# Will this change to a Trainium2 kernel pass its check?

The kernel runs 3 model parts in a row (pe, gru, lumina) on the 8 cores of one Trainium2 chip. It is written with Tile and Bass and kept as a source tree under src/, which a build step joins into one file. The check builds it, runs it in the instruction-level simulator with the race detector on, and compares the outputs with a reference. The source before the change passes.

## The change

~~~diff
--- a/src/common/banks.py
+++ b/src/common/banks.py
@@ -31,7 +31,7 @@
     ("late", (1, 3), "gru", "gru_out", ("gate_rx", "gate_z", "shift", "angles")),
     ("norm_x", (0, 2), "gru_out", "l_in", ()),
     ("rows1_late", (5,), "gru_out", "l_in", ()),
-    ("down_last", (5,), "l_in", "l_qkv", ("rows1_late",)),
+    ("warm_nall", (5,), "l_in", "l_qkv", ("rows1_late",)),
     ("warm_in", (3,), "l_in", "l_in", ()),
     ("pack", (0, 1, 2), "l_qkv", "l_qkv", ()),
     ("mean", (3, 4), "l_qkv", "l_qkv", ()),
--- a/src/gru/layer.py
+++ b/src/gru/layer.py
@@ -21,7 +21,7 @@
         if c == 0:
             state.first(self.k, self.g, self.small, self.blank)
         self.last = mark
-def run(k, entry, start, fold, angles):
+def run(k, entry, fold, angles):
     g, late = entry.g, output.Output(k, 2, 1, banks.of("late"))
     def seed():
         k.pe.after(k.act, fold.rows)
@@ -30,7 +30,7 @@
     def beside(parts):
         return lambda: [part() for part in parts]
     fills = {3: (fold.scale, fold.scale), 4: (fold.scale, fold.scale), 5: (fold.scale, fold.keep_shift)}
-    steps.run(k, g, entry.last, {0: start, 4: beside((angles, fold.shift)), 5: seed}, fills)
+    steps.run(k, g, entry.last, {4: beside((angles, fold.shift)), 5: seed}, fills)
     tables.use(k, tables.ATTENTION)
     return g, late
 class Early:
--- a/src/lumina/attention.py
+++ b/src/lumina/attention.py
@@ -3,7 +3,7 @@
 from src.lumina.config import HEADS, SCALE, TILES, TOKENS
 BANKS_MAX, BANKS_ROW, BANKS_SCORE, BANKS_OUT, BANKS_TURN = (banks.of(n) for n in ("l_max", "l_row", "l_score", "l_out", "l_turn"))
 EACH = 65
-def run(k, turns, v, beside, spare):
+def run(k, turns, v, beside):
     nc, sb = k.nc, k.sb
     maxima, rows, probs, divided = {}, {}, {}, {}
     turns[2].hold(k.pe)
@@ -29,12 +29,10 @@
     row(1)
     score(0)
     row(2)
-    spare()
-    spared = k.dve.n
     score(1)
     score(2)
     for h in range(HEADS):
-        k.pe.after(k.dve, spared if h == HEADS - 1 else maxima[h])
+        k.pe.after(k.dve, maxima[h])
         beside(h)
         out = sb.bank(BANKS_OUT[h])[:, 0 : TILES * EACH].rearrange("p (t e) -> p t e", e=EACH)
         for t in range(TILES):
--- a/src/lumina/layer.py
+++ b/src/lumina/layer.py
@@ -2,16 +2,10 @@
 def prefetch_early(k):
     for key, out, in_ in load.output_weights(k):
         k.stream.push(key, out, in_, [(k.pe, k.up_done[7])])
-class Late:
-    def __init__(self, k):
-        self.k, self.free, self.loads = k, [(k.pe, k.down_done)], load.mlp_weights(k)
-    def beside(self):
-        for key, pieces in self.loads[:-1]:
-            self.k.stream.pieces(key, pieces, self.free, 4)
-    def behind(self):
-        self.k.x.off(self.k.sp, "nall")
-        for key, pieces in self.loads[-1:]:
-            self.k.stream.pieces(key, pieces, self.free)
+def prefetch_late(k):
+    k.x.off(k.sp, "nall")
+    for key, pieces in load.mlp_weights(k):
+        k.stream.pieces(key, pieces, [(k.pe, k.down_done)])
 class Angles:
     def __init__(self, k):
         self.batch, self.mark = enter.load_angles(k), None
@@ -19,8 +13,8 @@
         self.turn = enter.spread_angles(k, self.batch)
     def make(self):
         self.mark = self.turn()
-def weigh_heads(k, turns, v, early, spare):
-    mixed = attention.run(k, turns, v, early.seed, spare)
+def weigh_heads(k, turns, v, early):
+    mixed = attention.run(k, turns, v, early.seed)
     output.partials(k, mixed)
     return mixed
 def middle(k, x, idle, fill):
--- a/src/lumina/mlp.py
+++ b/src/lumina/mlp.py
@@ -32,8 +32,8 @@
     nc, sb = k.nc, k.sb
     hid, half = {}, INPUT_PARTS[0].stop
     root = sb.l_rsall[:, :, :].rearrange("p r t -> p (r t)")
-    k.act.after(k.dve, shifted)
-    k.dve.after(k.dve, shifted)
+    for line in (k.pe, k.act, k.dve):
+        line.after(k.dve, shifted)
     def products(w, ps, j, chunks):
         for c in chunks:
             inst = nc.tensor.matmul(ps, lhsT=w[:, c, j * P : (j + 1) * P], rhs=sb.l_h2all[:, :, c], start=(c == 0), stop=(c == KC - 1), skip_group_check=True)
--- a/src/lumina/project.py
+++ b/src/lumina/project.py
@@ -68,8 +68,8 @@
     turns[0] = turn(k, 0, marks[0])
     turns[1] = turn(k, 1, marks[1])
     keep_values(k, 0, v0)
-    fill(6)
+    fill(2)
     turns[2] = turn(k, 2, marks[2])
-    fill(6)
+    fill(2)
     return turns, keep_values(k, 1, v1)
 
--- a/src/pe/layer.py
+++ b/src/pe/layer.py
@@ -66,7 +66,6 @@
     attention.run(k, projected, s, after_maxes, columns, keep)
     (own, first_tokens), read = own, read[-1]
     k.x.off(k.sp, "mix2")
-    k.stream.each(down_last, 2, 8)
     h2, parts = output.run(k, s, own.mark, first_tokens, lambda i, ready: mlp.first_part(k, i, ready), lambda mark, cols: mlp.move_residual(k, mark, cols))
     mod.send(k, read, [h2])
     act = mlp.up(k, h2, parts)
@@ -76,6 +75,7 @@
         k.x.off(line, "mix2")
     gru_layer.prefetch(k, lumina_load.projection_weights(k))
     lumina_layer.prefetch_early(k)
+    k.stream.each(down_last, 3, 2)
     k.gains = mod.gains(k)
     entry = gru_layer.Entry(k, gru_layer.small_loads(k, [(k.pe, k.up_done[0])]))
     angles = lumina_layer.Angles(k)
--- a/src/schedule.py
+++ b/src/schedule.py
@@ -23,10 +23,9 @@
         y, entry, angles = pe.run(k)
         angles.spread(k)
         ones, folded, y0_rows = enter.blank(k), fold.Fold(k), mlp.RowsOf(k, y, banks.of("rows0"))
-        weights = lumina.Late(k)
-        g, late = gru.run(k, entry, weights.beside, folded, angles.make)
+        g, late = gru.run(k, entry, folded, angles.make)
         x, free = enter.norm_and_send(k, g, late, lambda: y0_rows.turn(range(3)))
-        weights.behind()
+        lumina.prefetch_late(k)
         folded.scale()
         folded.weights()
         last = rows_of(k, sb.l_xT[:, 0:6], (k.dve, x), banks.of("rows1_late"), sb.g_y1[:, 1], k.act)
@@ -35,40 +34,41 @@
         for line, mark in free:
             k.pe.after(line, mark)
         project.seed(k, folded, (0,))
-        seventh = mlp.LateChunk(k, 7, banks.of("down_last"), [(k.act, last)])
-        seventh.some(20)
+        k.pe.after(k.act, last)
+        warm(k, banks.of("warm_nall"), 6)
         k.pe.after(k.act, narrow)
         project.seed(k, folded, (1,))
         blanked = enter.blank_rows(k)
         k.x.arrived(k.pool, "nall")
         wide_rows, narrow_rows = (0, sb.pe_y0n[:, 0, 0:768], (k.act, wide)), (8, sb.pe_y0n[0:32, 1, 0:768], (k.act, narrow))
         k.x.to_first([y0.pieces(k, wide_rows, narrow_rows), y1.pieces(k, (4, sb.g_y1[0:32, 1], (k.act, last)))])
-        turns, v = project.run(k, folded, angles.mark, ones, seventh.some)
+        turns, v = project.run(k, folded, angles.mark, ones, lambda count: warm(k, banks.of("warm_nall"), count))
         early, shifted, early_rows = gru.Early(k, g), [], []
         k.pe.after(k.pool, blanked)
-        mixed = lumina.weigh_heads(k, turns, v, early, lambda: mlp.output_chunk(k, y, 7, seventh.ps, seventh.mark))
-        sixth = mlp.LateChunk(k, 6, banks.of("down_late"), [mixed[2]])
+        mixed = lumina.weigh_heads(k, turns, v, early)
         def send_early():
             free = (k.act, k.act.n), (k.dve, k.dve.n)
             early.make()
             early.keep()
-            sixth.some(8)
+            late_sums(7, mixed[2])
             mark = early.rows()
             shifted.extend(mlp_of_lumina.shift_rows(k, free))
             k.pe.after(*mark)
             early_rows.append(mark)
+        def late_sums(m, free):
+            chunk = mlp.LateChunk(k, m, banks.of("down_late"), [free])
+            chunk.some()
+            mlp.output_chunk(k, y, m, chunk.ps, chunk.mark)
         def send_rows(part, rows, *ready):
             k.x.to_first([y2[part].pieces(k, (0, rows, *ready))])
             y2[part].sent(k)
-        x2 = lumina.middle(k, x, send_early, sixth.some)
+        x2 = lumina.middle(k, x, send_early, lambda: late_sums(6, (k.dve, y[7])))
         shifts = mlp_of_lumina.shift_columns(k, shifted)
-        mlp.output_chunk(k, y, 6, sixth.ps, sixth.mark)
         wide, narrow = mlp.late_rows(k, y, banks.of("rows0_late"))
         last_rows = (0, sb.pe_y0n[:, 0, 768:1024], (k.act, wide)), (8, sb.pe_y0n[0:32, 1, 768:1024], (k.act, narrow))
         k.x.to_first([y0_last.pieces(k, *last_rows), y1.pieces(k, (0, sb.g_y1[0:64, 0], *early_rows))])
         for out in (y1, y0_last):
             out.sent(k)
-        warm(k, banks.of("warm_wo2"), 10)
         tables.use(k, tables.SILU)
         y0.arrived(k, k.sp)
         k.x.arrived(k.sp, "h2b")
~~~

## Review

The diff renames the bank set down_last to warm_nall, drops Late, spare and the last start hook, and moves down_last loads after prefetch_early. This call asks where down_last, warm_nall, LateChunk, output_chunk, warm and the bank names are defined and used in src.

~~~text
$ grep -rnE 'down_last|warm_nall|down_late|LateChunk|output_chunk|down_done|warm_wo2|mlp_weights|\.pieces\(|stream\.each|def warm|rows0_late|shift_rows|shift_columns' src
src/main.py:18:        self.up_done, self.wo_done, self.down_done, self.cols, self.mod, self.norms, self.send_free = {}, 0, 0, 0, 0, None, ()
src/pe/layer.py:34:    down, down_last = load.down_weights(k)
src/pe/layer.py:49:        k.stream.each(down[2:], 3, 2)
src/pe/layer.py:62:            k.stream.each(down[:2], 3, 2, [(k.pe, k.mod)])
src/pe/layer.py:69:    k.stream.each(down_last, 2, 8)
src/pe/mlp.py:51:def output_chunk(k, y, m, ps, mark):
src/pe/mlp.py:72:        output_chunk(k, y, m, ps, k.pe.mark(inst))
src/pe/mlp.py:74:    k.down_done = k.pe.n
src/pe/mlp.py:76:class LateChunk:
src/gru/layer.py:10:            k.stream.pieces(key, parts, [(k.pe, mark), (k.pool, k.x2_moved), (k.dve, k.x2_read)], 6 if mark != up[7] else 4)
src/schedule.py:38:        seventh = mlp.LateChunk(k, 7, banks.of("down_last"), [(k.act, last)])
src/schedule.py:45:        k.x.to_first([y0.pieces(k, wide_rows, narrow_rows), y1.pieces(k, (4, sb.g_y1[0:32, 1], (k.act, last)))])
src/schedule.py:49:        mixed = lumina.weigh_heads(k, turns, v, early, lambda: mlp.output_chunk(k, y, 7, seventh.ps, seventh.mark))
src/schedule.py:50:        sixth = mlp.LateChunk(k, 6, banks.of("down_late"), [mixed[2]])
src/schedule.py:57:            shifted.extend(mlp_of_lumina.shift_rows(k, free))
src/schedule.py:61:            k.x.to_first([y2[part].pieces(k, (0, rows, *ready))])
src/schedule.py:64:        shifts = mlp_of_lumina.shift_columns(k, shifted)
src/schedule.py:65:        mlp.output_chunk(k, y, 6, sixth.ps, sixth.mark)
src/schedule.py:66:        wide, narrow = mlp.late_rows(k, y, banks.of("rows0_late"))
src/schedule.py:68:        k.x.to_first([y0_last.pieces(k, *last_rows), y1.pieces(k, (0, sb.g_y1[0:64, 0], *early_rows))])
src/schedule.py:71:        warm(k, banks.of("warm_wo2"), 10)
src/common/warm.py:1:def warm(k, bank, count):
src/common/banks.py:34:    ("down_last", (5,), "l_in", "l_qkv", ("rows1_late",)),
src/common/banks.py:50:    ("down_late", (5,), "l_wo", "l_wo", ()),
src/common/banks.py:52:    ("warm_wo2", (2,), "l_wo", "l_wo", ("part",)),
src/common/banks.py:53:    ("rows0_late", (7,), "l_wo", "l_wo", ("sum",)),
src/common/stream.py:24:            self.pieces(key, parts, free, most)
src/lumina/output.py:6:BANKS, BANKS_SUM, BANKS_NORM, BANK_SPARE = (banks.of(n) for n in ("part", "sum", "l_norm", "warm_wo2"))
src/lumina/layer.py:7:        self.k, self.free, self.loads = k, [(k.pe, k.down_done)], load.mlp_weights(k)
src/lumina/layer.py:10:            self.k.stream.pieces(key, pieces, self.free, 4)
src/lumina/layer.py:14:            self.k.stream.pieces(key, pieces, self.free)
src/lumina/mlp.py:8:def shift_rows(k, free):
src/lumina/mlp.py:22:def shift_columns(k, rows):
src/lumina/enter.py:41:    k.pool.after(k.pe, k.down_done)
src/lumina/enter.py:49:    k.pool.after(k.pe, k.down_done)
src/lumina/load.py:13:def mlp_weights(k):
~~~

The grep listed the definitions: output_chunk and LateChunk lie in src/pe/mlp.py, down_done is set there at line 74. This call, following LateChunk and output_chunk, asks which waits the late sums take, on which tiles, and whether some() still works without a count.

~~~text
$ cat -n src/pe/mlp.py | sed -n '46,125p'
46	    return act
47	def move_residual(k, mark, cols):
48	    k.pool.after(k.dve, mark)
49	    bias = k.sb.v_bdls[:, :].unsqueeze(2).broadcast_to([P, KC, cols.stop - cols.start])
50	    k.x2_moved = k.pool.mark(k.nc.gpsimd.tensor_add(k.sb.pe_x2[:, :, cols], k.sb.pe_x2e[:, :, cols], bias))
51	def output_chunk(k, y, m, ps, mark):
52	    k.dve.after(k.pe, mark)
53	    y[m] = k.dve.mark(
54	        k.nc.vector.scalar_tensor_tensor(
55	            out=k.sb.pe_y0[:, m], in0=ps, scalar=vectors.col(k, "pe_ls_m", m), in1=k.sb.pe_x2[:, m], op0=ALU.mult, op1=ALU.add
56	        )
57	    )
58	def down(k, act, follow):
59	    nc, sb = k.nc, k.sb
60	    y = {}
61	    k.dve.after(k.pool, k.x2_moved)
62	    for m in range(NOW):
63	        ps = sb.bank(BANKS_DOWN[m % 4])[:, 0:OWN]
64	        k.pe.after(k.act, act[HC // 2])
65	        k.pe.after(k.dve, y.get(m - 4))
66	        for j in range(HC):
67	            if m == 0:
68	                k.pe.after(k.act, act[j])
69	                if j % 4 == 0:
70	                    k.stream.wait(k.pe, f"w_dn{j // 4}")
71	            inst = nc.tensor.matmul(ps, lhsT=sb.w_dn[:, j, m * P : (m + 1) * P], rhs=sb.pe_hid[:, j], start=(j == 0), stop=(j == HC - 1))
72	        output_chunk(k, y, m, ps, k.pe.mark(inst))
73	        follow(m, y[m])
74	    k.down_done = k.pe.n
75	    return y
76	class LateChunk:
77	    def __init__(self, k, m, bank, free=()):
78	        self.k, self.free, self.next = k, free, 0
79	        self.ps, self.cols = k.sb.bank(bank)[:, 0:OWN], slice((m - NOW) * P, (m - NOW + 1) * P)
80	    def some(self, count=HC):
81	        k = self.k
82	        if not self.next:
83	            k.stream.wait(k.pe, "w_dn_last")
84	            for pair in self.free:
85	                k.pe.after(*pair)
86	        for j in range(self.next, min(self.next + count, HC)):
87	            inst = k.nc.tensor.matmul(self.ps, lhsT=k.sb.w_dn_last[:, j, self.cols], rhs=k.sb.pe_hid[:, j], start=(j == 0), stop=(j == HC - 1), skip_group_check=True)
88	        self.next += count
89	        if self.next >= HC:
90	            self.mark = k.pe.mark(inst)
91	class RowsOf:
92	    def __init__(self, k, y, banks):
93	        self.k, self.y = k, y
94	        self.a, self.b = k.sb.bank_bf(banks[0]), k.sb.bank_bf(banks[1])[0:32]
95	    def turn(self, chunks):
96	        k, sb = self.k, self.k.sb
97	        for m in chunks:
98	            k.pe.after(k.dve, self.y[m])
99	            k.nc.tensor.transpose(self.a[:, m * P : (m + 1) * P], sb.pe_y0[:, m, 0:P], sb.k_ident[:, :])
100	            inst = k.nc.tensor.transpose(self.b[:, m * P : (m + 1) * P], sb.pe_y0[:, m, P:OWN], sb.k_ident[:, :])
101	        self.turned = k.pe.mark(inst)
102	    def copy(self, cols):
103	        k, sb = self.k, self.k.sb
104	        k.act.after(k.pe, self.turned)
105	        wide = k.act.mark(k.nc.scalar.copy(sb.pe_y0n[:, 0, cols], self.a[:, cols]))
106	        return wide, k.act.mark(k.nc.scalar.copy(sb.pe_y0n[0:32, 1, cols], self.b[:, cols]))
107	def late_rows(k, y, bank):
108	    nc, sb, n = k.nc, k.sb, (KC - NOW) * P
109	    a, b, cols = sb.bank_bf(bank)[:, 0:n], sb.bank_bf(bank)[0:32, n : 2 * n], slice(NOW * P, KC * P)
110	    for m in range(NOW, KC):
111	        k.pe.after(k.dve, y[m])
112	        at = slice((m - NOW) * P, (m - NOW + 1) * P)
113	        nc.tensor.transpose(a[:, at], sb.pe_y0[:, m, 0:P], sb.k_ident[:, :])
114	        inst = nc.tensor.transpose(b[:, at], sb.pe_y0[:, m, P:OWN], sb.k_ident[:, :])
115	    k.act.after(k.pe, k.pe.mark(inst))
116	    wide = k.act.mark(nc.scalar.copy(sb.pe_y0n[:, 0, cols], a))
117	    return wide, k.act.mark(nc.scalar.copy(sb.pe_y0n[0:32, 1, cols], b))
~~~

The grep put shift_rows at line 8 and shift_columns at line 22 of src/lumina/mlp.py. This call asks what mark they return and what the waits on shifted, with the one added for PE, now order in that file.

~~~text
$ cat -n src/lumina/mlp.py | sed -n '1,80p'
1	from src.common import banks
2	from src.common.names import ACT, ALU, P
3	from src.lumina import mod, reduce
4	from src.common.warm import warm
5	from src.lumina.config import GATE_M, HC, INPUT_PARTS, KC, OWN, PARTS, TOKENS
6	BANKS_GATE, BANKS_UP, BANKS_DOWN, BANKS_SUM, BANKS_ROWS, BANKS_SHIFT = (banks.of(n) for n in ("gate", "gated", "part2", "sum2", "rows2", "shift2"))
7	AHEAD = 3
8	def shift_rows(k, free):
9	    nc, sb, rows = k.nc, k.sb, []
10	    for pair in (*free, (k.dve, k.gains)):
11	        k.pe.after(*pair)
12	    for i, (key, w, line, copy) in enumerate((("l_gate", sb.l_w_gate, k.act, nc.scalar.copy), ("l_up", sb.l_w_up, k.dve, nc.vector.tensor_copy))):
13	        for part in range(2):
14	            k.stream.wait(k.pe, f"{key}{part}")
15	        ps = sb.bank(BANKS_SHIFT[i])
16	        for c in range(KC):
17	            j, lhs = c % 4, sb.l_sh2[:, c : c + 1].broadcast_to([P, 32])
18	            inst = nc.tensor.matmul(ps[32 * j : 32 * j + 32], lhsT=lhs, rhs=w[:, c], start=c < 4, stop=c >= KC - 4, skip_group_check=True)
19	        line.after(k.pe, k.pe.mark(inst))
20	        rows.append((line, line.mark(copy(sb.l_srow[:, i], ps))))
21	    return rows
22	def shift_columns(k, rows):
23	    nc, sb, ps = k.nc, k.sb, k.sb.bank(BANKS_SHIFT[0])[:, 0 : 2 * HC]
24	    for pair in rows:
25	        k.pe.after(*pair)
26	    for n in range(2 * HC):
27	        lhs = sb.l_srow[:, n // HC, n % HC * P : (n % HC + 1) * P]
28	        inst = nc.tensor.matmul(ps[:, n : n + 1], lhsT=lhs, rhs=sb.k_32th[:, :], start=True, stop=True)
29	    k.dve.after(k.pe, k.pe.mark(inst))
30	    return k.dve.mark(nc.vector.tensor_copy(sb.l_bgu[:, :], ps))
31	def hidden(k, shifted, past):
32	    nc, sb = k.nc, k.sb
33	    hid, half = {}, INPUT_PARTS[0].stop
34	    root = sb.l_rsall[:, :, :].rearrange("p r t -> p (r t)")
35	    k.act.after(k.dve, shifted)
36	    k.dve.after(k.dve, shifted)
37	    def products(w, ps, j, chunks):
38	        for c in chunks:
39	            inst = nc.tensor.matmul(ps, lhsT=w[:, c, j * P : (j + 1) * P], rhs=sb.l_h2all[:, :, c], start=(c == 0), stop=(c == KC - 1), skip_group_check=True)
40	        return inst
41	    pairs = [(j, *(sb.bank(banks_of[j])[:, 0:TOKENS] for banks_of in (BANKS_GATE, BANKS_UP))) for j in range(HC)]
42	    k.x.arrived(k.pe, "h2a")
43	    for j, gate, up in pairs:
44	        products(sb.l_w_gate, gate, j, range(half))
45	        if j == HC // 2:
46	            k.pe.after(*past)
47	        products(sb.l_w_up, up, j, range(half))
48	    k.x.arrived(k.pe, "h2b")
49	    k.x.arrived(k.dve, "root")
50	    for j, gate, up in pairs:
51	        sg, u = sb.l_sg[:, j % 2], sb.l_u[:, j % 2]
52	        k.dve.after(k.pe, k.pe.mark(products(sb.l_w_gate, gate, j, range(half, KC))))
53	        k.dve.after(k.dve, hid.get(j - 2))
54	        k.act.after(k.dve, k.dve.mark(nc.vector.tensor_mul(sg, gate, root)))
55	        silu = k.act.mark(nc.scalar.activation(out=sg, in_=sg, func=ACT.Silu, bias=sb.l_bgu[:, j : j + 1], scale=1.0))
56	        k.dve.after(k.pe, k.pe.mark(products(sb.l_w_up, up, j, range(half, KC))))
57	        k.dve.chain(nc.vector.tensor_mul(u, up, root))
58	        k.dve.after(k.act, silu)
59	        bias = sb.l_bgu[:, HC + j : HC + j + 1]
60	        hid[j] = k.dve.mark(nc.vector.scalar_tensor_tensor(out=sb.l_hid[:, j], in0=u, scalar=bias, in1=sg, op0=ALU.add, op1=ALU.mult))
61	    return hid
62	def run(k, x2_mark, shifted, past, follow):
63	    nc, sb = k.nc, k.sb
64	    hid = hidden(k, shifted, past)
65	    k.send_free = k.x.so_far()
66	    k.stream.wait(k.pe, "l_down")
67	    spreads = []
68	    def product(m, j):
69	        k.pe.after(k.dve, hid[j])
70	        w, out = sb.l_w_down[:, j, m * P : (m + 1) * P], sb.bank(BANKS_DOWN[m % 4])[:, 0:TOKENS]
71	        return nc.tensor.matmul(out, lhsT=w, rhs=sb.l_hid[:, j], start=(j == 0), stop=(j == HC - 1))
72	    for m in range(AHEAD):
73	        for j in range(HC - 1):
74	            product(m, j)
75	    for m in range(KC):
76	        ps = sb.bank(BANKS_DOWN[m % 4])[:, 0:TOKENS]
77	        if m >= 4:
78	            k.pe.after(*spreads[m - 4])
79	        for j in range(HC - 1 if m < AHEAD else 0, HC):
80	            inst = product(m, j)
~~~

The grep put the bank table in src/common/banks.py, with down_last at line 34 and down_late at line 50. This call asks which bank sets overlap in banks 2, 5 and 7 and who may share them.

~~~text
$ cat -n src/common/banks.py | sed -n '1,80p'
1	from src.common.stages import STAGES
2	ROWS = (
3	    ("tile", (0, 1), "start", "qkv", ()),
4	    ("q", (2,), "start", "qkv", ()),
5	    ("k", (3,), "start", "qkv", ()),
6	    ("pair", (4, 5), "start", "qkv", ()),
7	    ("v", (6,), "start", "qkv", ()),
8	    ("spare", (7,), "start", "qkv", ()),
9	    ("max", (0, 1, 2), "att", "att", ()),
10	    ("max_first", (1, 2, 3, 4), "att", "att", ("max",)),
11	    ("score", (3, 4, 5), "att", "att", ("max_first",)),
12	    ("out", (6, 7), "att", "att", ()),
13	    ("own", (1, 2), "att", "att", ("max", "max_first")),
14	    ("wo0", (0,), "att", "att", ("max",)),
15	    ("norm0", (1, 2), "att", "att", ("max", "max_first", "own")),
16	    ("wo1", (0,), "wo", "wo", ()),
17	    ("norm1", (1, 2), "wo", "wo", ()),
18	    ("up0", (3, 4, 0, 1), "wo", "up", ("wo1", "norm1")),
19	    ("wo2", (5,), "wo", "wo", ()),
20	    ("norm2", (6, 7), "wo", "wo", ()),
21	    ("up", (2, 5, 6, 7), "up", "up", ()),
22	    ("down", (0, 1, 2, 3), "down", "down", ()),
23	    ("rows0", (4, 7), "gru_out", "gru_out", ()),
24	    ("gate_rx", (0, 1), "gru", "gru", ()),
25	    ("gate_z", (2, 3), "gru", "gru", ()),
26	    ("gate_h", (4,), "gru", "gru", ()),
27	    ("state", (5, 6), "down", "gru", ()),
28	    ("warm_gru", (7,), "gru", "gru", ()),
29	    ("shift", (7, 3), "gru", "gru", ("gate_z", "warm_gru")),
30	    ("angles", (1,), "gru", "gru", ("gate_rx",)),
31	    ("late", (1, 3), "gru", "gru_out", ("gate_rx", "gate_z", "shift", "angles")),
32	    ("norm_x", (0, 2), "gru_out", "l_in", ()),
33	    ("rows1_late", (5,), "gru_out", "l_in", ()),
34	    ("down_last", (5,), "l_in", "l_qkv", ("rows1_late",)),
35	    ("warm_in", (3,), "l_in", "l_in", ()),
36	    ("pack", (0, 1, 2), "l_qkv", "l_qkv", ()),
37	    ("mean", (3, 4), "l_qkv", "l_qkv", ()),
38	    ("l_v", (6, 7), "l_qkv", "l_qkv", ()),
39	    ("l_score", (0, 1, 2), "l_att", "l_att", ()),
40	    ("l_max", (3, 4, 6), "l_att", "l_att", ()),
41	    ("l_out", (3, 4, 5), "l_att", "l_att", ("l_max",)),
42	    ("l_turn", (3, 4), "l_att", "l_att", ("l_max", "l_out")),
43	    ("l_row", (7, 2), "l_att", "l_att", ("l_score",)),
44	    ("warm_att", (7,), "l_att", "l_att", ("l_row",)),
45	    ("early", (7,), "l_att", "l_att", ("l_row", "warm_att")),
46	    ("part", (0, 1, 2, 6), "l_wo", "l_wo", ()),
47	    ("sum", (7, 0), "l_wo", "l_wo", ("part",)),
48	    ("rows1_early", (3,), "l_wo", "l_wo", ()),
49	    ("l_norm", (3, 4), "l_wo", "l_wo", ("rows1_early",)),
50	    ("down_late", (5,), "l_wo", "l_wo", ()),
51	    ("shift2", (6, 1), "l_wo", "l_wo", ("part",)),
52	    ("warm_wo2", (2,), "l_wo", "l_wo", ("part",)),
53	    ("rows0_late", (7,), "l_wo", "l_wo", ("sum",)),
54	    ("gate", (0, 2, 3, 5), "l_ff", "l_ff", ()),
55	    ("gated", (1, 6, 4, 7), "l_ff", "l_ff", ()),
56	    ("part2", (0, 1, 2, 6), "l_down", "l_down", ()),
57	    ("sum2", (3, 4, 2, 6), "l_down", "l_down", ("part2",)),
58	    ("rows2", (5, 7, 0, 1), "l_down", "l_down", ("part2",)),
59	)
60	def checked(rows):
61	    stage, table = STAGES.index, {}
62	    for i, (name, banks, first, last, _) in enumerate(rows):
63	        for other, others, a, b, _ in rows[:i]:
64	            meet = stage(first) <= stage(b) and stage(a) <= stage(last) and set(banks) & set(others)
65	            assert not meet or other in rows[i][4], (other, name)
66	        table[name] = banks
67	    return table
68	TABLE = checked(ROWS)
69	def of(name):
70	    banks = TABLE[name]
71	    return banks[0] if len(banks) == 1 else banks
~~~

Those lines show bank 5 passing from rows1_late to warm_nall, l_out, down_late and gate; hidden() now holds PE on shifted; late_rows waits for y[6] and y[7]. Open hazards are stream counts, w_dn_last and pe_hid placement, bank 7 reuse, and queue order. This call asks how the stream counts and queues pieces.

~~~text
$ cat -n src/common/stream.py | sed -n '1,70p'
1	LANES, MOST = 12, 6
2	class Stream:
3	    def __init__(self, tc, sp):
4	        self.sp = sp
5	        self.sems = [tc.alloc_semaphore(f"stream_{i}") for i in range(LANES)]
6	        self.count = 0
7	        self.at = {}
8	    def push(self, key, out, in_, free=(), most=MOST):
9	        i, lane = self.count, self.count % LANES
10	        if i >= most:
11	            self.arrived(self.sp, i - most)
12	        for line, mark in free:
13	            self.sp.after(line, mark)
14	        self.sp.e.dma_start(out=out, in_=in_).then_inc(self.sems[lane], 16)
15	        self.at[key] = i
16	        self.count += 1
17	    def pieces(self, key, parts, free=(), most=MOST):
18	        for i, (out, in_) in enumerate(parts):
19	            self.push((key, i), out, in_, free, most)
20	        self.at[key] = self.count - 1, len(parts)
21	    def each(self, loads, most, chunks, free=()):
22	        for key, out, in_ in loads:
23	            parts = [(out[:, i : i + chunks], in_[:, i : i + chunks]) for i in range(0, out.shape[1], chunks)]
24	            self.pieces(key, parts, free, most)
25	    def wait(self, line, key):
26	        last, count = self.at[key] if isinstance(self.at[key], tuple) else (self.at[key], 1)
27	        for i in range(max(last - count + 1, last - LANES + 1), last + 1):
28	            self.arrived(line, i)
29	    def arrived(self, line, i):
30	        lane, value = i % LANES, 16 * (i // LANES + 1)
31	        name = f"stream_{lane}"
32	        if line.seen.get(name, 0) < value:
33	            line.e.wait_ge(self.sems[lane], value)
34	            line.seen[name] = value
~~~

The bank table shows rows0_late in bank 7, which gated reuses, and warm_wo2 in bank 2. Memory of the late operands is also open. This call asks where w_dn_last, pe_hid, pe_x2, pe_y0, the lumina weights and their neighbours are placed, loaded and read.

~~~text
$ grep -rnE 'w_dn_last|pe_hid|"pe_x2|pe_x2\b|"pe_y0|l_w_gate|l_w_up|l_w_down|l_wo"|l_w_o\b|"l_gate|"l_down|x2_read|x2_moved' src
src/main.py:19:        self.gains = self.x2_moved = self.x2_read = 0
src/pe/output.py:84:    k.x2_read = third.norm.centred
src/pe/mlp.py:9:    return k.nc.scalar.activation(out=k.sb.pe_hid[:, j, cols], in_=ps, func=ACT.Gelu_apprx_tanh, bias=vectors.col(k, "pe_b_up", j), scale=1.0)
src/pe/mlp.py:50:    k.x2_moved = k.pool.mark(k.nc.gpsimd.tensor_add(k.sb.pe_x2[:, :, cols], k.sb.pe_x2e[:, :, cols], bias))
src/pe/mlp.py:55:            out=k.sb.pe_y0[:, m], in0=ps, scalar=vectors.col(k, "pe_ls_m", m), in1=k.sb.pe_x2[:, m], op0=ALU.mult, op1=ALU.add
src/pe/mlp.py:61:    k.dve.after(k.pool, k.x2_moved)
src/pe/mlp.py:71:            inst = nc.tensor.matmul(ps, lhsT=sb.w_dn[:, j, m * P : (m + 1) * P], rhs=sb.pe_hid[:, j], start=(j == 0), stop=(j == HC - 1))
src/pe/mlp.py:83:            k.stream.wait(k.pe, "w_dn_last")
src/pe/mlp.py:87:            inst = k.nc.tensor.matmul(self.ps, lhsT=k.sb.w_dn_last[:, j, self.cols], rhs=k.sb.pe_hid[:, j], start=(j == 0), stop=(j == HC - 1), skip_group_check=True)
src/pe/plan.py:11:    ("w_dn_last", W_DN, (P, 32, 2 * P), BF, "att", "l_wo"),
src/pe/plan.py:37:    ("pe_x2e", W_QKV, (P, 8, 160), F32, "att", "up"),
src/pe/plan.py:38:    ("pe_x2", A0, (P, 8, 160), F32, "up", "l_wo"),
src/pe/plan.py:40:    ("pe_x2b0", A0 + 27328, (P, 8, FIRST), BF, "att", "att"),
src/pe/plan.py:44:    ("pe_x2b", A0 + 5120, (P, 8, 96), BF, "wo", "wo"),
src/pe/plan.py:50:    ("pe_hid", A0 + 29184, (P, 32, 160), BF, "wo", "l_wo"),
src/pe/plan.py:51:    ("pe_y0", A0 + 19200, (P, 8, 160), BF, "down", "l_wo"),
src/pe/plan.py:52:    ("pe_y0n", A0 + 21760, (P, 2, 1024), BF, "down", "l_wo"),
src/pe/load.py:31:    return out, [("w_dn_last", sb.w_dn_last[:, :, :], src[:, :, DN_COLS:1024])]
src/gru/layer.py:10:            k.stream.pieces(key, parts, [(k.pe, mark), (k.pool, k.x2_moved), (k.dve, k.x2_read)], 6 if mark != up[7] else 4)
src/gru/plan.py:8:    ("g_w_o", W0 + 55296, (P, 6, 768), BF, "down", "l_wo"),
src/gru/plan.py:12:    ("g_hT", G0 + 1920, (P, 6, 7, 32), BF, "down", "l_wo"),
src/gru/plan.py:18:    ("g_b_o", G0 + 11520, (1, 768), BF, "down", "l_wo"),
src/gru/plan.py:23:    ("g_y1", W_DN + 16384, (P, 2, 768), BF, "gru", "l_wo"),
src/gru/plan.py:24:    ("g_yT", A0 + 17664, (P, 6, 64), BF, "gru", "l_wo"),
src/common/stages.py:1:STAGES = ("start", "qkv", "att", "wo", "up", "down", "gru", "gru_out", "l_in", "l_qkv", "l_att", "l_wo", "l_ff", "l_down", "end")
src/common/banks.py:46:    ("part", (0, 1, 2, 6), "l_wo", "l_wo", ()),
src/common/banks.py:47:    ("sum", (7, 0), "l_wo", "l_wo", ("part",)),
src/common/banks.py:48:    ("rows1_early", (3,), "l_wo", "l_wo", ()),
src/common/banks.py:49:    ("l_norm", (3, 4), "l_wo", "l_wo", ("rows1_early",)),
src/common/banks.py:50:    ("down_late", (5,), "l_wo", "l_wo", ()),
src/common/banks.py:51:    ("shift2", (6, 1), "l_wo", "l_wo", ("part",)),
src/common/banks.py:52:    ("warm_wo2", (2,), "l_wo", "l_wo", ("part",)),
src/common/banks.py:53:    ("rows0_late", (7,), "l_wo", "l_wo", ("sum",)),
src/common/banks.py:56:    ("part2", (0, 1, 2, 6), "l_down", "l_down", ()),
src/common/banks.py:57:    ("sum2", (3, 4, 2, 6), "l_down", "l_down", ("part2",)),
src/common/banks.py:58:    ("rows2", (5, 7, 0, 1), "l_down", "l_down", ("part2",)),
src/lumina/output.py:11:        k.stream.wait(k.pe, f"l_w_o{i}")
src/lumina/output.py:17:        w = sb.l_w_o[:, chunk, m * P : (m + 1) * P]
src/lumina/mlp.py:12:    for i, (key, w, line, copy) in enumerate((("l_gate", sb.l_w_gate, k.act, nc.scalar.copy), ("l_up", sb.l_w_up, k.dve, nc.vector.tensor_copy))):
src/lumina/mlp.py:44:        products(sb.l_w_gate, gate, j, range(half))
(68 lines in all)
~~~

The diff shows middle and Late in src/lumina/layer.py and passes late sums to middle as its fill. This call asks where in middle the early sends and the fill stand.

~~~text
$ cat -n src/lumina/layer.py | sed -n '1,60p'
1	from src.lumina import attention, enter, load, output
2	def prefetch_early(k):
3	    for key, out, in_ in load.output_weights(k):
4	        k.stream.push(key, out, in_, [(k.pe, k.up_done[7])])
5	class Late:
6	    def __init__(self, k):
7	        self.k, self.free, self.loads = k, [(k.pe, k.down_done)], load.mlp_weights(k)
8	    def beside(self):
9	        for key, pieces in self.loads[:-1]:
10	            self.k.stream.pieces(key, pieces, self.free, 4)
11	    def behind(self):
12	        self.k.x.off(self.k.sp, "nall")
13	        for key, pieces in self.loads[-1:]:
14	            self.k.stream.pieces(key, pieces, self.free)
15	class Angles:
16	    def __init__(self, k):
17	        self.batch, self.mark = enter.load_angles(k), None
18	    def spread(self, k):
19	        self.turn = enter.spread_angles(k, self.batch)
20	    def make(self):
21	        self.mark = self.turn()
22	def weigh_heads(k, turns, v, early, spare):
23	    mixed = attention.run(k, turns, v, early.seed, spare)
24	    output.partials(k, mixed)
25	    return mixed
26	def middle(k, x, idle, fill):
27	    return output.finish(k, x, idle, fill)
~~~

The first grep named src/schedule.py as the file that orders the late chunks, and banks.py allows rows0_late in bank 7 before gated. This call asks what past is and what else follows on each engine between the late sums and the lumina MLP.

~~~text
$ cat -n src/schedule.py | sed -n '14,90p'
14	from src.pe import mlp
15	def run(k):
16	    with k.tc.manual_schedule(engines={mybir.EngineType.SP}):
17	        stages(k)
18	def stages(k):
19	    sb = k.sb
20	    y0, y0_last, y1 = Rows(k, "y0", 10, 768), Rows(k, "y0_last", 10, 256), Rows(k, "y1", 6, 768)
21	    y2 = [Rows(k, f"y2{i}", 2, P * (chunks.stop - chunks.start)) for i, chunks in enumerate(PARTS)]
22	    with passage(k, "all", [row[0] for row in sb.rows], (y0,), (y1, y0_last, *y2)):
23	        y, entry, angles = pe.run(k)
24	        angles.spread(k)
25	        ones, folded, y0_rows = enter.blank(k), fold.Fold(k), mlp.RowsOf(k, y, banks.of("rows0"))
26	        weights = lumina.Late(k)
27	        g, late = gru.run(k, entry, weights.beside, folded, angles.make)
28	        x, free = enter.norm_and_send(k, g, late, lambda: y0_rows.turn(range(3)))
29	        weights.behind()
30	        folded.scale()
31	        folded.weights()
32	        last = rows_of(k, sb.l_xT[:, 0:6], (k.dve, x), banks.of("rows1_late"), sb.g_y1[:, 1], k.act)
33	        y0_rows.turn(range(3, 6))
34	        wide, narrow = y0_rows.copy(slice(0, 768))
35	        for line, mark in free:
36	            k.pe.after(line, mark)
37	        project.seed(k, folded, (0,))
38	        seventh = mlp.LateChunk(k, 7, banks.of("down_last"), [(k.act, last)])
39	        seventh.some(20)
40	        k.pe.after(k.act, narrow)
41	        project.seed(k, folded, (1,))
42	        blanked = enter.blank_rows(k)
43	        k.x.arrived(k.pool, "nall")
44	        wide_rows, narrow_rows = (0, sb.pe_y0n[:, 0, 0:768], (k.act, wide)), (8, sb.pe_y0n[0:32, 1, 0:768], (k.act, narrow))
45	        k.x.to_first([y0.pieces(k, wide_rows, narrow_rows), y1.pieces(k, (4, sb.g_y1[0:32, 1], (k.act, last)))])
46	        turns, v = project.run(k, folded, angles.mark, ones, seventh.some)
47	        early, shifted, early_rows = gru.Early(k, g), [], []
48	        k.pe.after(k.pool, blanked)
49	        mixed = lumina.weigh_heads(k, turns, v, early, lambda: mlp.output_chunk(k, y, 7, seventh.ps, seventh.mark))
50	        sixth = mlp.LateChunk(k, 6, banks.of("down_late"), [mixed[2]])
51	        def send_early():
52	            free = (k.act, k.act.n), (k.dve, k.dve.n)
53	            early.make()
54	            early.keep()
55	            sixth.some(8)
56	            mark = early.rows()
57	            shifted.extend(mlp_of_lumina.shift_rows(k, free))
58	            k.pe.after(*mark)
59	            early_rows.append(mark)
60	        def send_rows(part, rows, *ready):
61	            k.x.to_first([y2[part].pieces(k, (0, rows, *ready))])
62	            y2[part].sent(k)
63	        x2 = lumina.middle(k, x, send_early, sixth.some)
64	        shifts = mlp_of_lumina.shift_columns(k, shifted)
65	        mlp.output_chunk(k, y, 6, sixth.ps, sixth.mark)
66	        wide, narrow = mlp.late_rows(k, y, banks.of("rows0_late"))
67	        last_rows = (0, sb.pe_y0n[:, 0, 768:1024], (k.act, wide)), (8, sb.pe_y0n[0:32, 1, 768:1024], (k.act, narrow))
68	        k.x.to_first([y0_last.pieces(k, *last_rows), y1.pieces(k, (0, sb.g_y1[0:64, 0], *early_rows))])
69	        for out in (y1, y0_last):
70	            out.sent(k)
71	        warm(k, banks.of("warm_wo2"), 10)
72	        tables.use(k, tables.SILU)
73	        y0.arrived(k, k.sp)
74	        k.x.arrived(k.sp, "h2b")
75	        mlp_of_lumina.run(k, x2, shifts, (k.act, narrow), send_rows)
76	        k.x.departed(k.pool, k.x.so_far())
77	    y0.store(k, k.outs[0], slice(0, 768), (k.nc.sync,) * 2)
78	    with passage(k, "wide", (), (y1, y0_last)):
79	        for out in (y1, y0_last):
80	            out.arrived(k, k.sp)
81	    y1.store(k, k.outs[1])
82	    y0_last.store(k, k.outs[0], slice(768, 1024))
83	    with passage(k, "first", (), y2[:1]):
84	        y2[0].arrived(k, k.sp)
85	    wide, narrow = (slice(P * chunks.start, P * chunks.stop) for chunks in PARTS)
86	    y2[0].store(k, k.outs[2], wide)
87	    with passage(k, "last", (), y2[1:]):
88	        y2[1].arrived(k, k.sp)
89	    y2[1].store(k, k.outs[2], narrow, (k.nc.sync, k.nc.scalar))
~~~

Stream lanes count cumulatively, so 16 pieces of w_dn_last stay covered, and it starts at W_DN from stage att. In schedule.py y[6] moves from after shift_columns into fill, so late_rows may lose a wait on the sum readers of bank 7. This call asks who reads that bank and when fill runs.

~~~text
$ cat -n src/lumina/output.py | sed -n '1,80p'
1	from src.common import banks, consts, norm
2	from src.common.names import P
3	from src.common.warm import warm
4	from src.lumina import mod, reduce
5	from src.lumina.config import EPS, GATE_A, INPUT_PARTS, KC, OWN, PARTS, TOKENS, WIDTH
6	BANKS, BANKS_SUM, BANKS_NORM, BANK_SPARE = (banks.of(n) for n in ("part", "sum", "l_norm", "warm_wo2"))
7	def partials(k, mixed):
8	    nc, sb = k.nc, k.sb
9	    spreads, banks_of = [], lambda m: sb.bank(BANKS[m % 4])[:, 0:TOKENS]
10	    for i in range(2):
11	        k.stream.wait(k.pe, f"l_w_o{i}")
12	    def product(m, chunk):
13	        if m >= 4 and chunk == 0:
14	            k.pe.after(*spreads[m - 4])
15	        for h in ((0, 1), (2,))[chunk]:
16	            k.pe.after(*mixed[h])
17	        w = sb.l_w_o[:, chunk, m * P : (m + 1) * P]
18	        return nc.tensor.matmul(banks_of(m), lhsT=w, rhs=sb.l_mix[:, chunk], start=chunk == 0, stop=chunk == 1)
19	    for m in range(4):
20	        product(m, 0)
21	    for m in range(KC):
22	        if m >= 4:
23	            product(m, 0)
24	        mark = k.pe.mark(product(m, 1))
25	        spreads.append(reduce.spread(k, m, banks_of(m), mark))
26	        reduce.send(k, "att", spreads, "nall")
27	def finish(k, x_mark, idle, fill):
28	    nc, sb = k.nc, k.sb
29	    idle()
30	    parts = []
31	    k.dve.after(k.dve, x_mark)
32	    for part, chunks in enumerate(PARTS):
33	        x2 = sb.l_x2[:, chunks]
34	        reduce.gated(k, "att", part, BANKS_SUM[part], GATE_A, x2)
35	        rounded = k.dve.mark(nc.vector.tensor_add(sb.l_x2b[:, chunks], x2, sb.l_xT[:, chunks]))
36	        x2_mark = k.dve.mark(nc.vector.tensor_add(x2, x2, sb.l_xT[:, chunks]))
37	        parts += [(sb.l_x2b[:, m], k.dve, rounded) for m in range(chunks.start, chunks.stop)]
38	    total = norm.sums(k, parts, BANKS_NORM[0], OWN)
39	    def gather(part, mark):
40	        chunks = INPUT_PARTS[part]
41	        k.pool.after(k.dve, mark)
42	        k.x.gather(f"h2{'ab'[part]}", sb.l_h2all[:, :, chunks].rearrange("p r c t -> p r (c t)"), sb.l_h2[:, chunks].rearrange("p c t -> p (c t)"), (k.pool, "att1"))
43	    steps = norm.split_norm(
44	        k, x2_mark, sb.l_x2[:, :, :], total, sb.l_c[:, :, :], sb.l_sq2[:, :, :], sb.l_rstd[:, 1], sb.l_rstd[:, 0], KC, OWN, WIDTH,
45	        consts.eps(k, EPS), BANKS_NORM, sb.l_h2[:, :, :], sb.l_g2[:, :], INPUT_PARTS, gather,
46	    )
47	    next(steps)
48	    warm(k, BANK_SPARE, 3)
49	    k.pool.after(k.act, norm.finish(steps))
50	    k.x.gather("root", sb.l_rsall[:, :, :], sb.l_rstd[:, 0])
51	    fill()
52	    return x2_mark
~~~

finish() calls fill without arguments after the norm, so y[6] on DVE stands behind the sum and norm work of DVE and bank 7 stays guarded. Open are the dropped hook in steps.run and SP's off on nall. This call asks how hooks are looked up and what off, arrived and down loads do.

~~~text
$ grep -rnE 'def (off|arrived|gather|departed|so_far|after|gated|spread|send|sums|run|prefetch|small_loads|shift|passage)\b|\.get\(|beside|W_DN|DN_COLS|sem_clear|\.off\(|at\[key\]' src
src/pe/first.py:29:        norm.turn(self.k, self.n, t, banks.of("tile"), project.BANK_SPARE, IDLE.get(t, 0))
src/pe/first.py:50:    def spread(self, i, *parts):
src/pe/first.py:67:def run(k, loads):
src/pe/first.py:155:    p.beside = [*(none,) * 6, value_product]
src/pe/norm.py:26:    k.dve.after(k.pe, s.turned.get(t - 4))
src/pe/norm.py:35:    k.pe.after(k.act, s.copied.get(t - 2))
src/pe/output.py:58:    def sums(self):
src/pe/output.py:64:def run(k, s, x_mark, first, part, move):
src/pe/layer.py:30:def run(k):
src/pe/layer.py:68:    k.x.off(k.sp, "mix2")
src/pe/layer.py:76:        k.x.off(line, "mix2")
src/pe/mlp.py:4:from src.pe.plan import DN_COLS
src/pe/mlp.py:7:NOW = DN_COLS // P
src/pe/mlp.py:37:        k.pe.after(k.act, act.get(j - 4))
src/pe/mlp.py:65:        k.pe.after(k.dve, y.get(m - 4))
src/pe/project.py:47:    k.pe.after(k.act, s.raw.get((i - 1, which)))
src/pe/project.py:51:    k.act.after(k.dve, s.angled.get((i - 2, which)))
src/pe/project.py:58:    k.pe.after(k.dve, s.values.get(i - 1))
src/pe/project.py:67:    cols, before = slice(t0, t0 + n), s.turns.get((i - 1, which))
src/pe/project.py:76:    cols, dst, before = slice(t0, t0 + n), (sb.pe_qa, sb.pe_ka)[which], s.turns.get((i - 1, which))
src/pe/plan.py:3:W_QKV, W_O, W_UP, W_DN, A0 = 4096, 10240, 26624, 92160, 157696
src/pe/plan.py:4:X_TILES = W_DN + 45056
src/pe/plan.py:5:DN_COLS = 6 * P
src/pe/plan.py:8:    ("w_qkvg", W_DN + 27648, (P, 3, 8, P), BF, "start", "qkv"),
src/pe/plan.py:11:    ("w_dn_last", W_DN, (P, 32, 2 * P), BF, "att", "l_wo"),
src/pe/plan.py:12:    ("w_dn", W_DN + 16384, (P, 32, DN_COLS), BF, "att", "down"),
src/pe/plan.py:15:    ("pe_hn", W_DN + 33792, (P, 4, 1024), BF, "start", "qkv"),
src/pe/plan.py:18:    ("pe_t2", W_DN + 41984, (P, 2, 512), BF, "start", "qkv"),
src/pe/attention.py:56:    free = (k.pe, s.weighed.get((j - 1, h, t + tiles - 1)))
src/pe/attention.py:64:    k.pe.after(k.dve, s.divided.get((j - 1, h)))
src/pe/attention.py:65:    for pair in s.kept.get(j - 1, ()) if h == 1 else ():
src/pe/attention.py:82:    k.dve.after(k.pe, s.turned.get(j - 1))
src/pe/attention.py:113:def run(k, p, s, after_maxes, ahead, behind):
src/pe/attention.py:123:    for call in p.beside:
src/pe/attention.py:127:    beside = len(maxes)
src/pe/attention.py:139:        while maxes and len(maxes) > beside - (i + 1 - WAIT) * beside / (len(units) - SPARE - WAIT):
src/pe/load.py:3:from src.pe.plan import DN_COLS
src/pe/load.py:11:        behind.get(t, lambda: None)()
src/pe/load.py:30:    out = [(f"w_dn{g}", sb.w_dn[:, j], src[:, j, 0:DN_COLS]) for g, j in enumerate(groups)]
src/pe/load.py:31:    return out, [("w_dn_last", sb.w_dn_last[:, :, :], src[:, :, DN_COLS:1024])]
(94 lines in all)
~~~

The placement of the late operands in src/pe/plan.py runs to l_wo, but the earlier listing was cut before the lumina plan. This call asks which offsets and stages the lumina tiles take, for the later mlp_weights loads.

~~~text
$ grep -rnE '^    \("[a-z0-9_]+", (W|A0|G0|[A-Z_0-9]+)|^[A-Z0-9_, ]+ = ' src/lumina/plan.py
3:W0 = 68608
4:V0 = 4096
5:L0, L1 = A0, A0 + 29184 + 18048
6:ROWS = (
7:    ("l_w_qkv", W0, (P, 12, 576), BF, "down", "l_qkv"),
8:    ("l_w_o", W0 + 13824, (P, 2, 1536), BF, "down", "l_wo"),
9:    ("l_w_mod", W_DN, (P, 12, 1152), BF, "start", "qkv"),
10:    ("l_w_gate", W0 + 47616, (P, 12, 512), BF, "gru", "l_ff"),
11:    ("l_w_up", W0 + 59904, (P, 12, 512), BF, "gru", "l_ff"),
12:    ("l_w_down", W0 + 72192, (P, 4, 1536), BF, "gru", "l_down"),
13:    ("l_silu", 3264, (P, 12), BF, "start", "wo"),
14:    ("l_modown", 3296, (P, 9), F32, "start", "gru"),
15:    ("l_mod", 3360, (P, 8, 9), F32, "start", "end"),
16:    ("l_g1", 3648, (P, 12), F32, "start", "end"),
17:    ("l_g2", 3712, (P, 12), F32, "start", "end"),
18:    ("l_th", 3776, (P, 12), F32, "start", "gru"),
19:    ("l_c0", 3872, (P, 12), F32, "start", "gru"),
21:    ("l_cx", L0 + 26240, (P, 6, 32), F32, "l_in", "l_in"),
22:    ("l_sqx", L0 + 27008, (P, 6, 32), BF, "l_in", "l_in"),
23:    ("l_rx", L0 + 27392, (P, 2, 32), F32, "l_in", "l_in"),
24:    ("l_nall", L0 + 7680, (P, 8, 6, 32), BF, "up", "l_qkv"),
25:    ("l_sh", 3936, (P, 12), BF, "start", "end"),
26:    ("l_brow", W0 + 22272, (P, 576), BF, "gru", "l_qkv"),
27:    ("l_f0", L0 + 5120, (P, 576), F32, "gru", "l_in"),
28:    ("l_f1", L0 + 10752, (P, 576), F32, "gru", "l_in"),
29:    ("l_f2", L0 + 13056, (P, 576), F32, "gru", "l_in"),
30:    ("l_f3", L0 + 15360, (P, 576), F32, "gru", "l_in"),
31:    ("l_f4", L0 + 52480, (P, 576), F32, "gru", "l_in"),
32:    ("l_f5", W0 + 19968, (P, 576), F32, "gru", "l_in"),
34:    ("l_angx", W0 + 84480, (P, 8, 2, 32, 2), BF, "gru", "l_in"),
35:    ("l_angn", L0 + 7424, (P, 2, 2, 32), BF, "up", "l_in"),
38:    ("l_recv", V0, (P, 8, 384), BF, "l_in", "l_down"),
39:    ("l_h2all", V0 + 6144, (P, 8, 12, 32), BF, "l_in", "l_ff"),
40:    ("l_sq", V0 + 18432, (P, 3, 256), BF, "l_qkv", "l_qkv"),
41:    ("l_rs", V0 + 19968, (P, 3, 256), F32, "l_qkv", "l_qkv"),
42:    ("l_ln", V0 + 23040, (P, 3, 256), F32, "l_qkv", "l_qkv"),
43:    ("l_qg", V0 + 26112, (P, 3, 256), BF, "l_qkv", "l_qkv"),
44:    ("l_t1", V0 + 27648, (P, 3, 256), BF, "l_qkv", "l_qkv"),
45:    ("l_t2", V0 + 29184, (P, 3, 256), BF, "l_qkv", "l_qkv"),
46:    ("l_qa", W_DN + 19456, (P, 3, 256), BF, "gru", "l_att"),
(63 lines in all)
~~~

The plan has l_w_gate, l_w_up and l_w_down above g_y1 with stages from gru, and w_dn_last held through l_wo below them, so the later loads share no bytes with it. The hook lookup was not in the list. This call asks how src/gru reads the hooks and fills.

~~~text
$ grep -rnE 'def run|def prefetch|hook|beside|fills|after_step|in calls|\.get\(|stream\.|start|idle|for c in|\[c\]' src/gru
src/gru/output.py:13:            k.nc.tensor.matmul(chunk[m], lhsT=sb.k_ident[:, :], rhs=rhs, start=m % self.each == 0, stop=False, skip_group_check=True)
src/gru/output.py:16:            k.nc.tensor.matmul(chunk[m], lhsT=lhs, rhs=sb.k_ones[0:1, 0 : self.n], start=False, stop=False, skip_group_check=True)
src/gru/output.py:18:            k.stream.wait(k.pe, f"g_w_o{i}")
src/gru/output.py:26:                for c in chunks:
src/gru/output.py:35:        return self.k.nc.tensor.matmul(self.banks[i][:, m], lhsT=lhs, rhs=rhs, start=False, stop=c == KC - 1, skip_group_check=True)
src/gru/layer.py:5:def prefetch(k, between):
src/gru/layer.py:7:    between = [(key, [(out[:, c : c + 4], in_[:, c : c + 4]) for c in range(0, 12, 4)]) for key, out, in_ in between]
src/gru/layer.py:10:            k.stream.pieces(key, parts, [(k.pe, mark), (k.pool, k.x2_moved), (k.dve, k.x2_read)], 6 if mark != up[7] else 4)
src/gru/layer.py:24:def run(k, entry, start, fold, angles):
src/gru/layer.py:30:    def beside(parts):
src/gru/layer.py:32:    fills = {3: (fold.scale, fold.scale), 4: (fold.scale, fold.scale), 5: (fold.scale, fold.keep_shift)}
src/gru/layer.py:33:    steps.run(k, g, entry.last, {0: start, 4: beside((angles, fold.shift)), 5: seed}, fills)
src/gru/state.py:10:    flags = dict(start=first, stop=last, skip_group_check=True)
src/gru/steps.py:11:def by_gate(k, lhs, rows, gates, out, start, stop):
src/gru/steps.py:17:        inst = k.nc.tensor.matmul(out[32 * j : 32 * j + 32, 0:n], lhsT=lhs, rhs=rhs, start=start, stop=stop, skip_group_check=True)
src/gru/steps.py:21:    calls = [lambda c=c: by_gate(k, sb.pe_y0[:, c, x0 : x0 + 2 * SEQ], sb.g_w_in[:, c], gates, out, c == 0, False) for c in range(KC)]
src/gru/steps.py:26:def of_state(k, g, s, gate, out, start):
src/gru/steps.py:27:    for c in range(KC):
src/gru/steps.py:29:        inst = by_gate(k, k.sb.g_hT[:, c, s], k.sb.g_w_back[:, c], gate, out, start and c == 0, c == KC - 1)
src/gru/steps.py:38:        k.stream.wait(k.pe, f"g_w_back{i}")
src/gru/steps.py:55:    k.act.after(k.dve, g.read.get(s - 1))
src/gru/steps.py:64:def run(k, g, y_last, calls, fills):
src/gru/steps.py:68:        k.stream.wait(k.pe, f"g_w_in{i}")
src/gru/steps.py:72:        zh, new = gates(k, g, s, products(k, g, s), fills.get(s, (none, none)))
src/gru/steps.py:75:        if s in calls:
src/gru/load.py:8:    return [(f"g_w_in{c}", parted(k.sb.g_w_in[:, c], src[:, c])) for c in range(KC)]
~~~

src/gru/steps.py line 75 guards its hooks with "if s in calls", so step 0 may lack one. Not opened: exchange off and arrived, reduce and norm, and who read the bytes of the late weights. The question for the run is whether the late sums and the moved loads leave the kernel correct.

## Verdict

1. The change sums chunk 7 in send_early and chunk 6 in fill, loads w_dn_last after prefetch_early and the lumina MLP weights after nall, and drops a warm-up.
2. Operands: plan.py holds w_dn_last (92160 to 108544), pe_hid, pe_x2 and pe_y0 through l_wo. l_w_gate starts at 68608 + 47616 = 116224, above w_dn_last. No overlap.
3. Counts: 32 / 2 = 16 pieces on 12 lanes. Stream.wait covers the last 12; cumulative lane values of 16 cover the first 4. Push waits for piece i - most, so a lane has one piece in flight.
4. Bank 5: the warm-up follows act's last; chunk 7 waits for mixed[2], chunk 6 for y[7], and late_rows puts PE behind y[6] before gate.
5. Bank 7: fill runs at output.py:51, after the sum and norm work issued on DVE, so y[6] still places late_rows behind it. gated reuses bank 7 after past, the ACT copy.
6. Bank 6: y[6] no longer follows the copy in shift_columns. The new PE wait on shifted in hidden() replaces this; it weighs most and holds.
7. Queue: the moved lumina MLP weight loads wait for down_done, already issued. The off on nall keeps its place before l_down; its code, and earlier readers of the late weights' bytes, were not read and stay open, judged likely harmless.

Forecast: passes.

## The check

~~~text
tile_stack_pe_gru_lumina.py: 47 modules, 2430 lines
Relative error of output 0 in the simulator: 2.944e-03
Relative error of output 1 in the simulator: 4.072e-03
Relative error of output 2 in the simulator: 4.550e-03
1 passed
~~~

## What the pass rests on

The changed kernel passed, which answers the run's question but not why. The safety of bank 6 rests on the PE wait that hidden() gained, since y[6] no longer follows shift_columns. This call asks whether taking only PE out of that loop opens an unordered access.

The PE wait on shifted in hidden() guards bank 6, from which DVE copies the shift columns into l_bgu. The up product for j = 1 writes the same bank, because gated is (1, 6, 4, 7), and it comes before PE waits on past at j = 2. y[6] and y[7], for which late_rows holds PE, are issued on DVE before that copy. Without the PE wait nothing that was read orders the copy before the up product, so the race detector should report a data race.

~~~diff
--- a/src/lumina/mlp.py
+++ b/src/lumina/mlp.py
@@ -32,7 +32,7 @@
     nc, sb = k.nc, k.sb
     hid, half = {}, INPUT_PARTS[0].stop
     root = sb.l_rsall[:, :, :].rearrange("p r t -> p (r t)")
-    for line in (k.pe, k.act, k.dve):
+    for line in (k.act, k.dve):
         line.after(k.dve, shifted)
     def products(w, ps, j, chunks):
         for c in chunks:
~~~

Data race: the race detector reports PE writing bank 6 for the up product of j = 1 in src/lumina/mlp.py while the DVE copy of shift_columns at line 30 reads that bank, with nothing ordering them.

~~~text
tile_stack_pe_gru_lumina.py: 47 modules, 2430 lines
E   concourse.bass_interp.WorkerRaceCondition: Worker process crashed during simulation: 2 (exit code 1), 5 (exit code 1), 6 (exit code 1), 7 (exit code 1), 8 (exit code 1)
E   Worker 2 raised bass_rust.PsumBankConflict: PSUM bank conflict (core 1): PE WRITE(psum_banks) and the earlier DVE READ(psum_banks) both use PSUM bank 6, partitions 0-31, and nothing orders them: the earlier instruction is DVE instruction #274 and engine PE is only synchronized with DVE instructions through #273. Two engines may not access one 2048-byte PSUM bank within the same 32-partition quadrant at the same time, reads included and whether or not their bytes overlap (here partitions 0-127 on DVE and 0-127 on PE): the bank is one single-ported RAM per partition and the hardware does not arbitrate. On trn2 the NEFF runs to completion and NRT reports TRAINIUM_NC_ERROR_TYPE_PSUM_COLLISION (NRT_EXEC_COMPLETED_WITH_ERR, code 1004), a colliding read can return corrupted data and a colliding Activation or DVE write is mostly dropped; measured for every pairing of a PE write, an Activation read or write and a DVE read or write in one block, clean across quadrants and across banks. Order the two with a semaphore wait, or put them on different banks. (neuron-cc's scheduler fences such p
E   Prior Instruction I-5573 : DVE TensorCopy wait:S[line_pe]>=339 out=[dt.float32@timed_kernel/l_bgu_231_set:[[8, 128], [1, 8]]] in=[dt.float32@psum_banks_set+3072:[[4096, 128], [1, 8]]]  update:S[line_dve]++1 layer=timed_kernel
E   Current Instruction I-6350 :  PE Matmult out=[dt.float32@psum_banks_set+3072:[[4096, 128], [1, 256]]] in=[dt.bfloat16@timed_kernel/l_h2all_207_set:[[3072, 128], [384, 8], [1, 32]], dt.bfloat16@timed_kernel/l_w_up_179_set+128:[[6144, 128], [1, 128]]] start_tensor_calc=True stop_tensor_calc=False tile_size=(128, 128) tile_position=(0, 0)  layer=timed_kernel
E   Prior READ AP: PhysicalAccessPattern(ap=[[4096, 128], [1, 8]], offset=3072, dtype=dt.float32, dynamic_ap_info=None, memref='psum_banks', memsetref='psum_banks_set', shape_register=None, bass_ap=None)
E   Current WRITE AP: PhysicalAccessPattern(ap=[[4096, 128], [1, 256]], offset=3072, dtype=dt.float32, dynamic_ap_info=None, memref='psum_banks', memsetref='psum_banks_set', shape_register=None, bass_ap=None)
E   Prior Instruction Traceback:
E     File "test_sim_stack_pe_gru_lumina.py", line 1161, in test_tile_stack_pe_gru_lumina
E       _rtest()
E     File "test_sim_stack_pe_gru_lumina.py", line 867, in test_tile_stack_pe_gru_lumina
E       _ret = tile_stack_pe_gru_lumina_kernel(tc, ins, outs)
E     File "src/main.py:35, in tile_stack_pe_gru_lumina_kernel
E       schedule__run(k)
E     File "src/schedule.py:17, in schedule__run
E       schedule__stages(k)
E     File "src/schedule.py:66, in schedule__stages
E       shifts = lumina_mlp__shift_columns(k, shifted)
E     File "src/lumina/mlp.py:30, in lumina_mlp__shift_columns
E       return k.dve.mark(nc.vector.tensor_copy(sb.l_bgu[:, :], ps))
E   Current Instruction Traceback:
E     File "test_sim_stack_pe_gru_lumina.py", line 1161, in test_tile_stack_pe_gru_lumina
E       _rtest()
E     File "test_sim_stack_pe_gru_lumina.py", line 867, in test_tile_stack_pe_gru_lumina
E       _ret = tile_stack_pe_gru_lumina_kernel(tc, ins, outs)
E     File "src/main.py:35, in tile_stack_pe_gru_lumina_kernel
E       schedule__run(k)
E     File "src/schedule.py:17, in schedule__run
E       schedule__stages(k)
E     File "src/schedule.py:75, in schedule__stages
E       lumina_mlp__run(k, x2, shifts, (k.act, narrow), send_rows)
E     File "src/lumina/mlp.py:64, in lumina_mlp__run
E       hid = lumina_mlp__hidden(k, shifted, past)
E     File "src/lumina/mlp.py:47, in lumina_mlp__hidden
E       products(sb.l_w_up, up, j, range(half))
E     File "src/lumina/mlp.py:39, in products
E       inst = nc.tensor.matmul(ps, lhsT=w[:, c, j * common_names__P : (j + 1) * common_names__P], rhs=sb.l_h2all[:, :, c], start=(c == 0), stop=(c == lumina_config__KC - 1), skip_group_check=True)
E   (The other workers' errors are in this exception's `raised`, and on stderr.)
1 failed
~~~

## Why

In the source before the change, output_chunk for chunk 6 was issued on DVE after the copy in shift_columns (src/lumina/mlp.py, line 30), and late_rows held PE for y[6], so PE was also behind that copy's read of bank 6. The change issues chunk 6 in fill, before the copy, and hidden() gains a PE wait on shifted. With that wait alone removed, worker 2 raised PsumBankConflict on bank 6: the up product at line 47 against DVE instruction #274, with PE synchronized only through #273. The runs do not isolate the moved w_dn_last loads or bank 5. In these runs, the up product's write to bank 6 held where PE waited for a DVE mark at or after the shift copy, and failed where PE was ordered only through the DVE instruction before it.

Read before the verdict: src/pe/mlp.py:46-125, src/lumina/mlp.py:1-80, src/common/banks.py:1-80, src/common/stream.py:1-70, src/lumina/layer.py:1-60, src/schedule.py:14-90, src/lumina/output.py:1-80.
